# Will this change to a Trainium2 kernel pass its check?

The kernel runs 3 model parts in a row (eva02, sana, gemma270) on the 8 cores of one Trainium2 chip. It is written with Tile and Bass and kept as a source tree under src/, which a build step joins into one file. The check builds it, runs it in the instruction-level simulator with the race detector on, and compares the outputs with a reference. The source before the change passes.

## The change

~~~diff
--- a/src/eva02/layer.py
+++ b/src/eva02/layer.py
@@ -17,7 +17,7 @@
     norm_in.begin(m, L)
 def projections(m, L, given, strided):
     act, dve = m.act, m.dve
-    warm.keep(m, 0, 5, m.const["hot_at"])
+    warm.keep(m, 0, 7, m.const["hot_at"])
     for i, banks in enumerate(((3, 4), (5, 7))):
         rope.widen(m, L, i)
         rope.tables(m, L, i, banks)
--- a/src/sana/layer.py
+++ b/src/sana/layer.py
@@ -10,9 +10,9 @@
     qkv.values(m, L, rows)
     mix.total(m, L, mix.trade(m, L))
     qkv.queries(m, L, cols)
+    project.begin(m, L, rows, 0, 1)
     beside_state()
 def from_state(m, L, cols, rows, beside_norm):
-    project.begin(m, L, rows, 0, 1)
     project.project(m, L, rows)
     back = beside_norm()
     project.turned(m, L, cols)
--- a/src/schedule.py
+++ b/src/schedule.py
@@ -81,25 +81,27 @@
             return turn_keys([3], [7], m.act)
         there = []
         sana.to_state(m, S, scols, rows, E.y_at, beside_norm, lambda: gemma_tables.build(m, G, gcols))
-        sana.from_state(m, S, scols, rows, lambda: turn_keys((4, 5, 6), (7, 1, 2), m.dve, m.dve, m.dve))
-        m.stream.issue(upto="s_down3")
-        load_cache(m, G, "v", [], [0])
-        m.stream.issue()
+        m.stream.issue(upto="s_up1")
     with tc.manual_schedule(engines={mybir.EngineType.SP}):
-        last_layer(m, E, S, G, outs, there, y0_all, y1_all, rows)
-def last_layer(m, E, S, G, outs, there, y0_all, y1_all, rows):
-    nc, wait = m.nc, m.exchange
-    with m.section("y0_there"):
-        wait.await_at_first(there[0], y0_all)
-    store(nc, m.pid, outs[0], y0_all, E.y)
+        with m.section("y0_there"):
+            m.exchange.await_at_first(there[0], y0_all)
+        store(nc, m.pid, outs[0], y0_all, E.y)
+        with m.section("sana"):
+            sana.from_state(m, S, scols, rows, lambda: turn_keys((4, 5, 6), (7, 1, 2), m.dve, m.dve, m.dve))
+            m.stream.issue(upto="s_down3")
+            load_cache(m, G, "v", [], [0])
+            m.stream.issue()
+        last_layer(m, S, G, outs, y1_all, rows)
+def last_layer(m, S, G, outs, y1_all, rows):
+    nc, wait, there = m.nc, m.exchange, []
     tail, cut = sana.finish(m, S, rows, G.y1_width), SANA.SPANS[2][0]
     with m.section("gemma270_scores"):
         m.preload("Sqrt")
         gemma.to_scores(m, G, tail, S.y_at, lambda: there.append(wait.to_first("y1", y1_all, S.y, S.y_at[0:3], slice(0, cut))))
     with m.section("gemma270_values"):
-        gemma.from_scores(m, G, tail, lambda: wait.to_first("y1_last", y1_all, S.y, S.y_at[3:], slice(cut, None), there[1]))
+        gemma.from_scores(m, G, tail, lambda: wait.to_first("y1_last", y1_all, S.y, S.y_at[3:], slice(cut, None), there[0]))
     with m.section("y1_there"):
-        wait.await_at_first(there[1], y1_all, 2)
+        wait.await_at_first(there[0], y1_all, 2)
     with m.section("gemma270_rest"):
         gemma.rest(m, G)
         wait.settle()
~~~

## Review

The change moves the second half of the Sana layer into the manual SP schedule, moves project.begin earlier and raises warm.keep from 5 to 7. What does src/schedule.py show around the moved lines?

~~~text
$ cat -n src/schedule.py | sed -n '78,115p'
78	        load_cache(m, G, "v", [E.v_done], [1])
79	        def beside_norm():
80	            there.append(m.exchange.to_first("y0", y0_all, E.y, [at for _, at in E.y_at]))
81	            return turn_keys([3], [7], m.act)
82	        there = []
83	        sana.to_state(m, S, scols, rows, E.y_at, beside_norm, lambda: gemma_tables.build(m, G, gcols))
84	        sana.from_state(m, S, scols, rows, lambda: turn_keys((4, 5, 6), (7, 1, 2), m.dve, m.dve, m.dve))
85	        m.stream.issue(upto="s_down3")
86	        load_cache(m, G, "v", [], [0])
87	        m.stream.issue()
88	    with tc.manual_schedule(engines={mybir.EngineType.SP}):
89	        last_layer(m, E, S, G, outs, there, y0_all, y1_all, rows)
90	def last_layer(m, E, S, G, outs, there, y0_all, y1_all, rows):
91	    nc, wait = m.nc, m.exchange
92	    with m.section("y0_there"):
93	        wait.await_at_first(there[0], y0_all)
94	    store(nc, m.pid, outs[0], y0_all, E.y)
95	    tail, cut = sana.finish(m, S, rows, G.y1_width), SANA.SPANS[2][0]
96	    with m.section("gemma270_scores"):
97	        m.preload("Sqrt")
98	        gemma.to_scores(m, G, tail, S.y_at, lambda: there.append(wait.to_first("y1", y1_all, S.y, S.y_at[0:3], slice(0, cut))))
99	    with m.section("gemma270_values"):
100	        gemma.from_scores(m, G, tail, lambda: wait.to_first("y1_last", y1_all, S.y, S.y_at[3:], slice(cut, None), there[1]))
101	    with m.section("y1_there"):
102	        wait.await_at_first(there[1], y1_all, 2)
103	    with m.section("gemma270_rest"):
104	        gemma.rest(m, G)
105	        wait.settle()
106	    for name, a, b in (("xm", 0, 80), ("parts", 80, 128)):
107	        with m.section(f"{name}_sent"):
108	            wait.pass_after(wait.sent[name], y1_all)
109	        store(nc, m.pid, outs[1], y1_all, S.y, a, b)
110	    nc.sync.dma_start(out=outs[2].rearrange("n (k d) -> (n k) d", d=128), in_=G.rows[0 : 16 * 5, :])
~~~

The program in src/schedule.py calls sana.to_state and sana.from_state from src/sana/layer.py. Which calls does each half contain, and in what order?

~~~text
$ cat -n src/sana/layer.py | sed -n '1,60p'
1	from src.common import pair
2	from src.sana import config as C, ffn, mix, norm_in, project, qkv
3	def to_state(m, L, cols, rows, y0_at, beside_norm, beside_state):
4	    qkv.begin(m, rows, ("k", 2), ("v", 0))
5	    back = beside_norm()
6	    norm_in.turned(m, L, cols, y0_at)
7	    back()
8	    m.dve.mark(m.nc.vector.memset(L.part, 0.0))
9	    qkv.keys(m, L, rows)
10	    qkv.values(m, L, rows)
11	    mix.total(m, L, mix.trade(m, L))
12	    qkv.queries(m, L, cols)
13	    beside_state()
14	def from_state(m, L, cols, rows, beside_norm):
15	    project.begin(m, L, rows, 0, 1)
16	    project.project(m, L, rows)
17	    back = beside_norm()
18	    project.turned(m, L, cols)
19	    m.stream.hold("s_down2", m.exchange.sent["s_hT"])
20	    m.preload("Gelu_apprx_tanh")
21	    ffn.clear_old(m, L)
22	    back()
23	    ffn.up(m, L, cols)
24	    L.sums = sums = pair.Sums(m, "s_part", L.part_peer, L.sent)
25	    rounded = []
26	    for c, (lane, (a, b)) in enumerate(zip((m.act, m.dve, m.act), C.SPANS)):
27	        rounded.append(sums.round(lane, 4 + c, a, b, ffn.down(m, L, rows, 1, c, 4)))
28	        if c == 1:
29	            sums.send(0, b, *rounded)
30	    sums.send(a, b, rounded[2])
31	    ffn.down(m, L, rows, 0, 0, 0)
32	def finish(m, L, rows, needed):
33	    add = lambda c: L.sums.add(c, *C.SPANS[c])
34	    take = lambda c, a, b, mark: L.y_at.append(pair.finish(m, L.x1, L.y, c, C.SPANS[c][0], a, b, mark))
35	    ffn.down(m, L, rows, 0, 1, 0, range(9))
36	    take(0, *C.SPANS[0], add(0))
37	    ffn.down(m, L, rows, 0, 1, 0, range(9, C.HID_KT))
38	    a, b = C.SPANS[1]
39	    summed = add(1)
40	    take(1, a, needed, summed)
41	    ffn.down(m, L, rows, 0, 2, 0, range(3))
42	    yield
43	    take(1, needed, b, summed)
44	    for a, b in ((3, 5), (5, 9), (9, C.HID_KT)):
45	        ffn.down(m, L, rows, 0, 2, 0, range(a, b))
46	        if b < C.HID_KT:
47	            yield
48	    take(2, *C.SPANS[2], add(2))
49	    yield
~~~

Two issue calls of the stream are moved with their arguments, and one with the limit s_up1 is added in front of the new section. How does src/common/stream.py order and guard its loads?

~~~text
$ cat -n src/common/stream.py | sed -n '1,80p'
1	from src.common import arena
2	from src.common.arena import BF16
3	def ktiles(w, a, b, rows=None):
4	    lo, hi = rows or (0, w.shape[0])
5	    return w[lo:hi, a:b].rearrange("(k p) n -> p k n", p=128)
6	class Load:
7	    def __init__(self, name, parts):
8	        self.name, self.parts = name, parts
9	        self.ready = self.freed = self.slot = None
10	        self.after = ()
11	class Stream:
12	    def __init__(self, m):
13	        self.m = m
14	        ring = m.sbuf.place("ring", [128, arena.SLOTS, arena.SLOT_BYTES // 2], BF16, "ring", 0)
15	        self.slots = [ring[:, i, :] for i in range(arena.SLOTS)]
16	        self.sems = [m.tc.alloc_semaphore(f"slot{i}") for i in range(arena.SLOTS)]
17	        self.level = [0] * arena.SLOTS
18	        self.loads, self.issued, self.by_name = [], 0, {}
19	    def plan(self, loads):
20	        for load in loads:
21	            i = len(self.loads)
22	            load.slot = i % arena.SLOTS
23	            self.level[load.slot] += 16 * len(load.parts)
24	            load.ready = (self.sems[load.slot], self.level[load.slot], None)
25	            self.loads.append(load)
26	            self.by_name[load.name] = load
27	    def view(self, load, part):
28	        at, shape, _ = load.parts[part]
29	        n = 1
30	        for d in shape[1:]:
31	            n *= d
32	        flat = self.slots[load.slot][0 : shape[0], at : at + n]
33	        return flat if len(shape) == 2 else flat.rearrange("p (a b) -> p a b", b=shape[2])
34	    def use(self, name, part=0):
35	        load = self.by_name[name]
36	        self.m.pe.wait(load.ready)
37	        return self.view(load, part)
38	    def use_all(self, name, n):
39	        load = self.by_name[name]
40	        self.m.pe.wait(load.ready)
41	        tiles = sum(shape[1] for _, shape, _ in load.parts)
42	        return self.slots[load.slot][:, 0 : tiles * n].rearrange("p (k n) -> p k n", n=n)
43	    def done(self, name, mark):
44	        self.by_name[name].freed = mark
45	    def hold(self, name, *marks):
46	        self.by_name[name].after = marks
47	    def issue(self, upto=None):
48	        lane = self.m.sp
49	        while self.issued < len(self.loads):
50	            i = self.issued
51	            load = self.loads[i]
52	            if i >= arena.SLOTS:
53	                lane.wait(self.loads[i - arena.SLOTS].freed)
54	            lane.wait(*load.after)
55	            for part, (_, _, source) in enumerate(load.parts):
56	                lane.e.dma_start(out=self.view(load, part), in_=source).then_inc(self.sems[load.slot], 16)
57	            self.issued += 1
58	            if load.name == upto:
59	                return
~~~

The diff moves await_at_first for y0 ahead of the second half of Sana. How does src/common/exchange.py wait and count there?

~~~text
$ cat -n src/common/exchange.py | sed -n '1,80p'
1	from concourse.replica_groups import get_cc_xor_peer_info, get_hbm_peer
2	from src.common.arena import FP32, WIDTH
3	ARMS, CORES = 128, 8
4	ENGINES = 8
5	def route_to_first(logical):
6	    peer = get_cc_xor_peer_info(logical, logical % CORES)
7	    mask, kept = peer.peer_dma_mask, 0
8	    for bit in range(16):
9	        if mask >> bit & 1 and kept.bit_count() < ENGINES:
10	            kept |= 1 << bit
11	    assert kept.bit_count() == ENGINES
12	    return peer.peer_pid, peer.peer_routing_id, kept
13	class Exchange:
14	    PAIR_ENGINES = 16
15	    def __init__(self, m):
16	        self.m = m
17	        self.at = 0
18	        self.sent = {}
19	    def box(self, name, shape, dtype):
20	        n = WIDTH[dtype]
21	        for d in shape[1:]:
22	            n *= d
23	        t = self.m.sbuf.place(name, shape, dtype, "mail", self.at)
24	        self.at += -(-n // 32) * 32
25	        return t
26	    def semaphores(self, name):
27	        return self.m.tc.alloc_semaphore(f"{name}_there"), self.m.tc.alloc_semaphore(f"{name}_here")
28	    def spread(self, name, out, in_, after, **pattern):
29	        m = self.m
30	        there, here = self.semaphores(name)
31	        m.pool.wait(*after)
32	        m.nc.gpsimd.remote_dma_broadcast_einops(out, in_, remote_sem=there, local_sem=here, **pattern)
33	        self.sent[name] = (here, m.nc.gpsimd.remote_dma_broadcast_local_sem_inc, None)
34	        return (there, 16, None)
35	    def hello(self, after):
36	        out = self.box("hello", [128, 8, 2], FP32)
37	        return self.spread("hello", out[0:16], self.m.const["zero"][0:16, 0:2], [after], repeat="R p c -> S p R c")
38	    def to_peer(self, name, out, in_, after):
39	        m, g = self.m, self.m.nc.gpsimd
40	        there, here = self.semaphores(name)
41	        m.pool.wait(*after)
42	        for arm in g.switch_core_id(n=ARMS):
43	            peer = get_hbm_peer(arm.pa)
44	            assert peer.peer_dma_mask.bit_count() == self.PAIR_ENGINES
45	            g.remote_dma(out, in_, there, here, peer.peer_pid, peer.peer_routing_id, peer.peer_dma_mask)
46	        self.sent[name] = (here, self.PAIR_ENGINES, None)
47	        return (there, self.PAIR_ENGINES, None)
48	    def to_first(self, name, whole, in_, after, cols=slice(None), there=None):
49	        m, g = self.m, self.m.nc.gpsimd
50	        there, here = there or m.tc.alloc_semaphore(f"{name}_there"), m.tc.alloc_semaphore(f"{name}_here")
51	        m.pool.wait(*after)
52	        for arm in g.switch_core_id(n=ARMS):
53	            rank = arm.logical % CORES
54	            if rank:
55	                g.remote_dma(whole[rank * 128 : (rank + 1) * 128, cols], in_[:, cols], there, here, *route_to_first(arm.logical))
56	            else:
57	                g.sem_inc(here, ENGINES)
58	        self.sent[name] = (here, ENGINES, None)
59	        m.named.append(whole)
60	        return there
61	    def await_at_first(self, there, whole, parts=1):
62	        m, s = self.m, self.m.nc.sync
63	        total = (CORES - 1) * ENGINES * parts
64	        s.wait_ge(there, (m.pid == 0) * total)
65	        s.clobber_nop([s.lower_ap(whole)])
66	        m.also[m.sp.mark(s.nop())] = [whole]
67	    def pass_after(self, mark, whole):
68	        m, s = self.m, self.m.nc.sync
69	        m.sp.wait(mark)
70	        s.keepalive_nop([s.lower_ap(whole)])
71	        m.also[m.sp.mark(s.nop())] = [whole]
72	    def settle(self, *arrivals):
73	        self.m.pool.wait(*self.sent.values(), *arrivals)
~~~

The diff moves project.begin into to_state. What does src/sana/project.py allocate, clear and read in begin?

~~~text
$ cat -n src/sana/project.py | sed -n '1,80p'
1	from concourse import mybir
2	from src.common import dense, turn
3	from src.common.norm import Moments
4	from src.sana import config as C, mix, plan
5	OP = mybir.AluOpType
6	BANKS = (6, 7, 0)
7	def begin(m, L, rows, *chunks):
8	    for c in chunks:
9	        a, b = c * C.CHUNK, (c + 1) * C.CHUNK
10	        spans = [(lo, hi) for lo, hi in ((a, min(b, C.Y_WIDTH)), (C.Y_WIDTH, b)) if lo < hi]
11	        y = [(lo - a, m.const["eye"], L.y0[:, lo % C.Y_WIDTH : lo % C.Y_WIDTH + hi - lo]) for lo, hi in spans]
12	        dense.begin(m, BANKS[c], C.CHUNK, rows.row("sana_b_o", a, b), *y)
13	def tiles(m, L, c, ks):
14	    w, last = plan.weights(m, "o", c * C.CHUNK, (c + 1) * C.CHUNK), ks[-1] == C.KT - 1
15	    done = dense.group(m, BANKS[c], C.CHUNK, lambda k: L.mixT[:, k, :], w, ks, None, lambda k: L.mixT_at[k], first=False, last=last)
16	    if last and c == C.CHUNKS - 1:
17	        plan.read(m, "o", done)
18	    return done
19	def project(m, L, rows):
20	    pieces = mix.shares(m, L)
21	    next(pieces)
22	    for a, b in mix.PIECES[:-1]:
23	        next(pieces)
24	        tiles(m, L, 0, range(a, b))
25	    next(pieces, None)
26	    L.m2, L.x1_at = Moments(m, L.shelf, "s_m2", C.CHUNKS), []
27	    for c, bank in enumerate(BANKS):
28	        a, b = c * C.CHUNK, (c + 1) * C.CHUNK
29	        done = tiles(m, L, c, range(C.KT) if c else range(*mix.PIECES[-1]))
30	        if c == 0:
31	            begin(m, L, rows, 2)
32	        eps = m.const["eps_sana"] if c == C.CHUNKS - 1 else None
33	        L.x1_at.append((a, L.m2.leave(c, m.psum.bank(bank, C.CHUNK), L.x1[:, a:b], done, eps)))
34	        m.bank_free(L.x1_at[-1][1], bank)
35	def turned(m, L, cols):
36	    m.act.wait(cols.ready)
37	    m.dve.wait(cols.ready)
38	    pieces = [((0, 1), 4, m.act), ((2, 3, 4), 6, m.act), ((5, 6, 7, 8), 5, m.dve)]
39	    L.h2T_at = turn.normalized(m, L.m2, L.x1, L.x1_at, L.z, L.hT, pieces, lambda k: cols.col("sana_g_m", k), lambda k: cols.col("sana_b_m", k))
40	    L.peer_at = m.exchange.to_peer("s_hT", L.hT_peer, L.hT, list(L.h2T_at.values()))
~~~

project.begin opens banks 6 and 7 in src/sana/project.py; the new place is ahead of gemma_tables.build. A bank opened there could collide with that build, SP order could block at the y0 wait, and ring slots could be reused early. How does src/common/machine.py guard banks and waits?

~~~text
$ cat -n src/common/machine.py | sed -n '1,80p'
1	from contextlib import contextmanager
2	from concourse import mybir
3	from src.common import arena
4	class Lane:
5	    def __init__(self, tc, engine, name):
6	        self.e = engine
7	        self.sem = tc.alloc_semaphore(f"{name}_count")
8	        self.n, self.seen, self.section = 0, {}, None
9	    def enter(self, section):
10	        self.n, self.section = 0, section
11	        self.seen = {k: v for k, v in self.seen.items() if k[1] is None}
12	    def mark(self, inst):
13	        inst.then_inc(self.sem, 1)
14	        self.n += 1
15	        return (self.sem, self.n, self.section)
16	    @property
17	    def so_far(self):
18	        return (self.sem, self.n, self.section)
19	    def wait(self, *marks):
20	        for m in marks:
21	            if isinstance(m, list):
22	                self.wait(*m)
23	            elif m is not None and m[2] in (None, self.section):
24	                sem, value, section = m
25	                key = (id(sem), section)
26	                if self.seen.get(key, 0) < value:
27	                    self.e.wait_ge(sem, value)
28	                    self.seen[key] = value
29	class Batch:
30	    def __init__(self, tc, name):
31	        self.sem = tc.alloc_semaphore(name)
32	        self.n = 0
33	    def add(self, lane, out, in_):
34	        lane.e.dma_start(out=out, in_=in_).then_inc(self.sem, 16)
35	        self.n += 16
36	    @property
37	    def all(self):
38	        return (self.sem, self.n, None)
39	class Machine:
40	    def __init__(self, tc, ins):
41	        nc = tc.nc
42	        self.tc, self.nc, self.ins = tc, nc, ins
43	        self.pe = Lane(tc, nc.tensor, "pe")
44	        self.act = Lane(tc, nc.scalar, "act")
45	        self.dve = Lane(tc, nc.vector, "dve")
46	        self.pool = Lane(tc, nc.gpsimd, "pool")
47	        self.sp = Lane(tc, nc.sync, "sp")
48	        self.lanes = (self.pe, self.act, self.dve, self.pool, self.sp)
49	        self.sbuf = arena.Sbuf(nc)
50	        self.psum = arena.Psum(nc)
51	        self.const = {}
52	        self.stream = None
53	        self.exchange = None
54	    @contextmanager
55	    def section(self, name):
56	        done = {}
57	        for lane in self.lanes:
58	            lane.enter(name)
59	        self.psum.free = [None] * 8
60	        before = {i.name for i in self.nc.all_instructions()}
61	        with self.tc.tile_critical(name=name, done=done):
62	            self.also, self.named = {}, []
63	            yield self
64	            body = [i for i in self.nc.all_instructions() if i.name not in before]
65	            mine = [*self.sbuf.touched(body), self.psum.t[:], *self.named]
66	            for lane in self.lanes[:4]:
67	                if lane.n:
68	                    done[(lane.sem, lane.n)] = mine
69	            for (sem, value, _), tensors in self.also.items():
70	                done[(sem, value)] = tensors
71	    def preload(self, function):
72	        self.nc.scalar.preload_act_table(getattr(mybir.ActivationFunctionType, function))
73	    def bank_wait(self, bank):
74	        self.pe.wait(self.psum.free[bank])
75	    def bank_free(self, mark, *banks):
76	        for b in banks:
77	            self.psum.free[b] = mark
~~~

The bank hazard between project.begin and the table build is open. Which banks does src/gemma270/tables.py take, and on which engines?

~~~text
$ cat -n src/gemma270/tables.py | sed -n '1,80p'
1	from concourse import mybir
2	OP = mybir.AluOpType
3	def build(m, L, cols):
4	    v, dve = m.nc.vector, m.dve
5	    dve.wait(cols.ready, m.exchange.sent["mix"])
6	    c = cols.t
7	    dve.mark(v.tensor_scalar(L.one_plus, c[:, 0:20], 1.0, None, OP.add))
8	    dve.mark(v.tensor_copy(L.gain[:, 0:4, :], c[:, 20:22].unsqueeze(1).to_broadcast([128, 4, 2])))
9	    dve.wait(dve.mark(v.tensor_copy(L.gain[:, 4, :], c[:, 22:24])))
10	    cos, sin = c[:, 24:25], c[:, 25:26]
11	    dve.mark(v.tensor_scalar(L.rot[:, 0, :, :], L.gain, cos, None, OP.mult))
12	    dve.mark(v.tensor_scalar(L.rot[:, 1, :, 0:1], L.gain[:, :, 1:2], sin, -1.0, OP.mult, OP.mult))
13	    L.tables_at = dve.mark(v.tensor_scalar(L.rot[:, 1, :, 1:2], L.gain[:, :, 0:1], sin, None, OP.mult))
14	def one_plus(L, i, n):
15	    return L.one_plus[:, 5 * i : 5 * i + 5].unsqueeze(2).to_broadcast([128, 5, n])
~~~

project.begin hands its bank to dense.begin. What does src/common/dense.py wait for there, and what closes the group?

~~~text
$ cat -n src/common/dense.py | sed -n '1,60p'
1	def group(m, bank, cols, lhs, rhs, tiles, bias=None, ready=lambda k: None, first=True, last=True):
2	    t = m.nc.tensor
3	    out = m.psum.bank(bank, cols)
4	    if first:
5	        m.bank_wait(bank)
6	    for i, k in enumerate(tiles):
7	        m.pe.wait(ready(k))
8	        inst = t.matmul(out, lhs(k), rhs(k), start=first and i == 0, stop=last and bias is None and i == len(tiles) - 1, skip_group_check=not (first and last))
9	    if bias is not None:
10	        hot, row = bias
11	        inst = t.matmul(out, hot, row, start=False, stop=last, skip_group_check=not (first and last))
12	    return m.pe.mark(inst)
13	def begin(m, bank, cols, *terms):
14	    m.bank_wait(bank)
15	    (hot, row), *others = terms
16	    m.nc.tensor.matmul(m.psum.bank(bank, cols), hot, row, start=True, stop=False, skip_group_check=True)
17	    for at, lhs, rhs in others:
18	        m.nc.tensor.matmul(m.psum.bank(bank)[:, at : at + rhs.shape[1]], lhs, rhs, start=False, stop=False, skip_group_check=True)
19	def turned(m, bank, lhs, rhs, tiles, ks, ready=lambda k: None):
20	    m.bank_wait(bank)
21	    for i, tile in enumerate(tiles):
22	        for j, k in enumerate(ks):
23	            m.pe.wait(ready(k))
24	            w = lhs(k, tile)
25	            out = m.psum.bank(bank)[0 : w.shape[1], i * 128 : (i + 1) * 128]
26	            inst = m.nc.tensor.matmul(out, w, rhs(k), start=j == 0, stop=j == len(ks) - 1)
27	    return m.pe.mark(inst)
~~~

The stream limits s_up1 and s_down3 are names of loads. In which order and with how many parts does src/sana/plan.py list them, and where are the Sana tiles placed?

~~~text
$ cat -n src/sana/plan.py | sed -n '1,80p'
1	from src.common.arena import BF16, FP32, Shelf, region_start
2	from src.common.stream import Load, ktiles
3	from src.sana import config as C
4	Y0_AT = 27904
5	def weights(m, n, a, b):
6	    return lambda k: m.stream.use(f"s_{n}{k // 3}")[:, k % 3, a:b]
7	def read(m, n, mark):
8	    for i in range(3):
9	        m.stream.done(f"s_{n}{i}", mark)
10	class Plan:
11	    def __init__(self, m, y0):
12	        self.y0, self.y_at = y0, []
13	        assert y0.tensor.manual_sbuf_range[0] == region_start("work") + Y0_AT
14	        w = Shelf(m.sbuf, "s", "work")
15	        self.z = w.put("z", [128, C.D], BF16)
16	        self.hT = w.put("hT", [128, C.KT, 128], BF16)
17	        self.x1 = w.put("x1", [128, C.D], FP32)
18	        self.mix = w.put("mix", [128, C.D], BF16)
19	        self.mixT = w.put("mixT", [128, C.KT, 128], BF16)
20	        self.part = w.put("part", [128, 8 * C.SHARE], FP32)
21	        self.total = w.put("total", [128, C.SHARE], BF16)
22	        self.den = w.put("den", [128, 4, C.GROUPS], FP32)
23	        self.shelf = w
24	        mark = w.at + 1024
25	        w2 = Shelf(m.sbuf, "s", "work", mark)
26	        self.k = w2.put("k", [128, C.D], BF16)
27	        self.v = w2.put("v", [128, C.HEADS, C.WITH_SUM], BF16)
28	        self.qT = w2.put("qT", [128, C.KT, 128], BF16)
29	        assert w2.at <= Y0_AT, w2.at
30	        w3 = Shelf(m.sbuf, "s", "work", mark)
31	        self.hidT = w3.put("hidT", [128, 2, C.HID_KT, 128], BF16)
32	        self.y = w3.put("y", [128, C.D], BF16)
33	        self.sent = w3.put("sent", [128, C.D], BF16)
34	        assert w3.at <= Y0_AT, w3.at
35	        self.hT_peer = m.exchange.box("s_hT_peer", [128, C.KT, 128], BF16)
36	        self.part_peer = m.exchange.box("s_part_peer", [128, C.D], BF16)
37	        self.shares = m.exchange.box("s_shares", [128, 8, C.SHARE], FP32)
38	        self.state = m.exchange.box("s_state", [128, 8 * C.SHARE], BF16)
39	def loads(ins):
40	    w = {k: ins["sana_w_" + k] for k in ("q", "k", "v", "o", "mup", "mdown")}
41	    out = []
42	    for n in "kvqo":
43	        for i in range(3):
44	            out.append(Load(f"s_{n}{i}", [(0, [128, 3, C.D], ktiles(w[n][i * 384 : (i + 1) * 384, :], 0, C.D))]))
45	    for c, (a, b) in enumerate(C.UP):
46	        out.append(Load(f"s_up{c}", [(0, [128, C.KT, b - a], ktiles(w["mup"], a, b))]))
47	    for i in range(3):
48	        out.append(Load(f"s_down{i}", [(0, [128, 3, C.D], ktiles(w["mdown"][i * 384 : (i + 1) * 384, :], 0, C.D))]))
49	    tail = [(0, [128, 2, C.D], ktiles(w["mdown"][1152:1408, :], 0, C.D)), (2 * C.D, [128, 1, C.D], ktiles(w["mdown"][C.HID - 128 :, :], 0, C.D))]
50	    out.append(Load("s_down3", tail))
51	    return out
~~~

The table build in src/gemma270/tables.py uses no bank, so banks 6 and 7 stay untouched by it; Lane.wait in src/common/machine.py drops marks of another section. How does src/common/arena.py place tiles and compute touched?

~~~text
$ cat -n src/common/arena.py | sed -n '1,80p'
1	from concourse import mybir
2	FP32, BF16 = mybir.dt.float32, mybir.dt.bfloat16
3	WIDTH = {FP32: 4, BF16: 2}
4	BASE, END = 16512, 228320
5	SLOT_BYTES, SLOTS = 7168, 15
6	REGIONS = {
7	    "const": 10624,
8	    "ring": SLOT_BYTES * SLOTS,
9	    "early": 34816,
10	    "mail": 15680,
11	}
12	REGIONS["work"] = END - BASE - sum(REGIONS.values())
13	def region_start(name):
14	    at = BASE
15	    for key, size in REGIONS.items():
16	        if key == name:
17	            return at
18	        at += size
19	    raise KeyError(name)
20	class Sbuf:
21	    def __init__(self, nc):
22	        self.nc = nc
23	        self.placed = {}
24	        nc.alloc_sbuf_tensor("slab", [128, END - BASE], mybir.dt.uint8)
25	        assert nc.sbuf_base == END, nc.sbuf_base
26	    def place(self, name, shape, dtype, region, offset):
27	        n = WIDTH[dtype]
28	        for d in shape[1:]:
29	            n *= d
30	        assert offset % 32 == 0 and offset + n <= REGIONS[region], f"{name}: {offset}+{n} > {REGIONS[region]}"
31	        at = region_start(region) + offset
32	        self.placed[name] = self.nc.alloc_sbuf_tensor_at(name, list(shape), dtype, offset=at)[:]
33	        return self.placed[name]
34	    def touched(self, instructions):
35	        aps = [getattr(a, "bass_ap", None) for i in instructions for a in (*i.ins, *i.outs)]
36	        names = {a.tensor.name for a in aps if a is not None}
37	        return [t for t in self.placed.values() if t.tensor.name in names]
38	class Shelf:
39	    def __init__(self, sbuf, prefix, region, offset=0):
40	        self.sbuf, self.prefix, self.region, self.at = sbuf, prefix, region, offset
41	    def put(self, name, shape, dtype):
42	        n = WIDTH[dtype]
43	        for d in shape[1:]:
44	            n *= d
45	        t = self.sbuf.place(f"{self.prefix}_{name}", shape, dtype, self.region, self.at)
46	        self.at += -(-n // 32) * 32
47	        return t
48	class Psum:
49	    def __init__(self, nc):
50	        self.t = nc.alloc_psum_tensor("banks", [128, 8, 512], FP32)
51	        self.free = [None] * 8
52	    def bank(self, b, cols=512):
53	        return self.t[:, b, 0:cols]
54	    def banks(self, b, n):
55	        return self.t[:, b : b + n, :]
56	    def half_words(self, b, cols=1024):
57	        return self.t[:, b, :].bitcast(BF16)[:, 0:cols]
~~~

The meaning of a section boundary depends on tile_critical, called in src/common/machine.py. What do the documentation pages say on critical sections?

~~~text
$ grep -rnE critical docs
(library or docs, not printed)
~~~

src/common/arena.py gives 15 slots; src/common/machine.py releases touched tensors through done. The grep has hits in docs/trainium-docs/programming-models/02-tile.md. What does entry to a section with done wait for, and on which engines?

~~~text
$ cat -n docs/trainium-docs/programming-models/02-tile.md | sed -n '114,188p'
(library or docs, not printed)
~~~

By 02-tile.md, in a section with done each body instruction is held behind the earlier work on its own tensors; when a tile is listed, Tile holds the code after the section that depends on what the body did with it until the listed value is reached. At the section's edges it also orders aliases, that is, tensors which alloc_sbuf_tensor_at put on common bytes under different names. hidT shares bytes with k, v and qT in src/sana/plan.py. E.y, as S.y0, starts at Y0_AT, and the assertion on w3 in src/sana/plan.py keeps hidT, y and sent from reaching past it. Does the changed kernel pass with the boundary inside the Sana layer?

## Verdict

1. The change puts sana.to_state and sana.from_state into two sections, awaits and stores y0 between them, opens banks 6 and 7 before the table build and adds two warm matmuls.
2. Banks: tables.py lines 3 to 13 use DVE and no bank. dense.begin leaves no mark, but PE order and the later marked groups order readers of banks 6 and 7.
3. Boundary: Lane.wait drops marks of another section. machine.py lines 65 to 68 list touched tensors and PSUM at the lane counts; what the next section does with these tensors, or with aliases of them, is ordered behind those counts, so hidT is ordered behind what eva02_sana did with k, v and qT. Remote, stream and batch marks carry None and survive.
4. Ring: 15 slots. s_up2, index 14 within Sana, reuses the slot of the load just before s_k0; later loads reuse slots of s_k0 onward. Boundary waits cover those read before; project.py line 17 marks s_o inside the new section.
5. SP order: core 0 now waits for y0 before s_up2. The other cores send y0 in to_state, before the shares trade, so no send of y0 waits on the new section.
6. The y0 store reads E.y; Sana's w3 tiles end at or before Y0_AT.
7. The new list there holds y1 at index 0, and its uses match.
8. The weightiest risk is step 3, an access beyond the listed counts that nothing else orders; none was found, so a pass is likely. The Rust scheduler was not read.

Forecast: passes.

## The check

~~~text
tile_stack_eva02_sana_gemma270.py: 43 modules, 2022 lines
Relative error of output 0 in the simulator: 4.591e-03
Relative error of output 1 in the simulator: 4.178e-03
Relative error of output 2 in the simulator: 5.570e-03
1 passed
~~~

## What the pass rests on

The check passed, with relative errors of 4.591e-03, 4.178e-03 and 5.570e-03. The pass does not show which wait matters. The new boundary drops the qT marks, so the listed ACT count is the candidate. Does the race detector report the qT or bank accesses when section eva02_sana lists no tensor at that count?

The ACT count that Machine.section lists for eva02_sana guards qT, written by the ACT activations of qkv.queries, and banks 0 to 2, which they read. Lane.wait drops L.qT_at in section sana and the bank marks are reset. With no tensor at that ACT count, the PE, DVE and pool counts do not cover the last activations, and L.state_at comes from the DVE sum. The PE matmuls of mix.shares should then read qT or overwrite those banks without order: a data race.

~~~diff
--- a/src/common/machine.py
+++ b/src/common/machine.py
@@ -65,7 +65,7 @@
             mine = [*self.sbuf.touched(body), self.psum.t[:], *self.named]
             for lane in self.lanes[:4]:
                 if lane.n:
-                    done[(lane.sem, lane.n)] = mine
+                    done[(lane.sem, lane.n)] = [] if lane is self.act and name == "eva02_sana" else mine
             for (sem, value, _), tensors in self.also.items():
                 done[(sem, value)] = tensors
     def preload(self, function):
~~~

Data race: the build should pass and the race detector should report RaceCondition between an ACT activation of src/sana/qkv.py line 63 and a PE matmul of src/sana/mix.py line 23, on s_qT or on PSUM banks.

~~~text
tile_stack_eva02_sana_gemma270.py: 43 modules, 2022 lines
E   concourse.bass_interp.WorkerRaceCondition: Worker process crashed during simulation: 1 (exit code 1), 2 (exit code 1), 3 (exit code 1), 4 (exit code 1), 5 (exit code 1), 6 (exit code 1), 7 (exit code 1), 8 (exit code 1)
E   Worker 1 raised bass_rust.RaceCondition: Single-core race (core 0)
E   READ(timed_kernel/s_qT_141) without proper synchronization with prior op WRITE(timed_kernel/s_qT_141) which is Activation instruction #103, but this READ is only synchronized with Activation instructions through #102.
E   Prior Instruction I-4736 : ACT Activation wait:S[pe_count]>=157 out=[dt.bfloat16@timed_kernel/s_qT_141_set:[[1152, 128], [1, 128]]] in=[dt.float32@banks_set:[[4096, 128], [1, 128]], dt.float32@timed_kernel/c_cols_s_207_set+36:[[57, 128], [1, 1]], 1, 0] func=ActivationFunctionType.Relu  update:S[act_count]++1 layer=timed_kernel
E   Current Instruction I-4861 :  PE Matmult wait:S[state_there]>=16 out=[dt.float32@banks_set:[[4096, 128], [1, 33]]] in=[dt.bfloat16@timed_kernel/s_state_148_set:[[304, 32], [1, 33]], dt.bfloat16@timed_kernel/s_qT_141_set:[[1152, 32], [1, 128]]] start_tensor_calc=True stop_tensor_calc=True tile_size=(32, 128) tile_position=(0, 0)  layer=timed_kernel
E   Prior WRITE AP: PhysicalAccessPattern(ap=[[1152, 128], [1, 128]], offset=0, dtype=dt.bfloat16, dynamic_ap_info=None, memref='timed_kernel/s_qT_141', memsetref='timed_kernel/s_qT_141_set', shape_register=None, bass_ap=None)
E   Current READ AP: PhysicalAccessPattern(ap=[[1152, 32], [1, 128]], offset=0, dtype=dt.bfloat16, dynamic_ap_info=None, memref='timed_kernel/s_qT_141', memsetref='timed_kernel/s_qT_141_set', shape_register=None, bass_ap=None)
E   Shadow view of prior WRITE:614
E   Shadow view of current READ:1499
E   Prior Instruction Traceback:
E     File "test_sim_stack_eva02_sana_gemma270.py", line 1161, in test_tile_stack_eva02_sana_gemma270
E       _rtest()
E     File "test_sim_stack_eva02_sana_gemma270.py", line 867, in test_tile_stack_eva02_sana_gemma270
E       _ret = tile_stack_eva02_sana_gemma270_kernel(tc, ins, outs)
E     File "src/main.py:12, in tile_stack_eva02_sana_gemma270_kernel
E       schedule__program(tc, ins, outs)
E     File "src/schedule.py:83, in schedule__program
E       sana_layer__to_state(m, S, scols, rows, E.y_at, beside_norm, lambda: gemma270_tables__build(m, G, gcols))
E     File "src/sana/layer.py:12, in sana_layer__to_state
E       sana_qkv__queries(m, L, cols)
E     File "src/sana/qkv.py:63, in sana_qkv__queries
E       mark = m.act.mark(m.nc.scalar.activation(L.qT[:, c * 3 + t, :], src, sana_qkv__ACT.Relu, bias=cols.col("sana_b_q", c * 3 + t), scale=1.0))
E   Current Instruction Traceback:
E     File "test_sim_stack_eva02_sana_gemma270.py", line 1161, in test_tile_stack_eva02_sana_gemma270
E       _rtest()
E     File "test_sim_stack_eva02_sana_gemma270.py", line 867, in test_tile_stack_eva02_sana_gemma270
E       _ret = tile_stack_eva02_sana_gemma270_kernel(tc, ins, outs)
E     File "src/main.py:12, in tile_stack_eva02_sana_gemma270_kernel
E       schedule__program(tc, ins, outs)
E     File "src/schedule.py:90, in schedule__program
E       sana_layer__from_state(m, S, scols, rows, lambda: turn_keys((4, 5, 6), (7, 1, 2), m.dve, m.dve, m.dve))
E     File "src/sana/layer.py:16, in sana_layer__from_state
E       sana_project__project(m, L, rows)
E     File "src/sana/project.py:21, in sana_project__project
E       next(pieces)
E     File "src/sana/mix.py:23, in sana_mix__shares
E       inst = t.matmul(m.psum.bank(j)[:, at], L.qT[rows, g, :], L.state[rows, at], start=True, stop=True)
E   caused by RuntimeError: in instruction I-4861: OpDebugInfo(OpDebugInfoData { op_name: None, tensorizer_id: None, filename: Some("tile_stack_eva02_sana_gemma270.py"), lineno: Some(1707), bass_funcname: Some("sana_mix__shares"), kernel_name: Some("test_tile_stack_eva02_sana_gemma270:timed_kernel"), 
E   (The other workers' errors are in this exception's `raised`, and on stderr.)
1 failed
~~~

## Why

The change puts qkv.queries and mix.shares in different sections, eva02_sana and sana. Lane.wait in src/common/machine.py skips a lane's mark from another section, so L.qT_at no longer orders the PE read of s_qT. The passing version lists the touched tensors, s_qT among them, at the final act_count of eva02_sana. The try emptied that list and left the other lanes' lists, and worker 1 raised RaceCondition on core 0: the matmul of src/sana/mix.py line 23 was synchronized with Activation instructions through #102, while #103 wrote s_qT. The runs do not isolate the s_qT entry from the others taken off that count, nor the ring or the y0 order. The read of s_qT held with its in-section mark before the change and with the listed ACT count after it, and raced with neither.

Read before the verdict: src/schedule.py:78-115, src/sana/layer.py:1-60, src/common/stream.py:1-80, src/common/exchange.py:1-80, src/sana/project.py:1-80, src/common/machine.py:1-80, src/gemma270/tables.py:1-80, src/common/dense.py:1-60, src/sana/plan.py:1-80, src/common/arena.py:1-80, docs/trainium-docs/programming-models/02-tile.md:114-188.
